# Will this change to a Trainium2 kernel pass its check?

The kernel runs 3 model parts in a row (siglip, confl, internlm) on the 8 cores of one Trainium2 chip. It is written with Tile and Bass and kept as a source tree under src/, which a build step joins into one file. The check builds it, runs it in the instruction-level simulator with the race detector on, and compares the outputs with a reference. The source before the change passes.

## The change

~~~diff
--- a/src/common/attention.py
+++ b/src/common/attention.py
@@ -4,20 +4,21 @@
 ACT = mybir.ActivationFunctionType
 AX = mybir.AxisListType
 COMBOS = 8
-PV = ((2, 3), (4, 7))
+SCORES = (0, 1, 3)
+PV = ((2, 2), (4, 7))
 def score(nc, a, s, n, i, q, k):
-    if n + i > 1:
-        nc.tensor.wait_ge(s.at_e, n + i - 1)
-    nc.tensor.matmul(a.f32(i % 2), q(i % 2, i // 2), k(i % 2), start=True, stop=True).then_inc(s.at_s, 1)
+    if n + i > 2:
+        nc.tensor.wait_ge(s.at_e, n + i - 2)
+    nc.tensor.matmul(a.f32(SCORES[i % 3]), q(i % 2, i // 2), k(i % 2), start=True, stop=True).then_inc(s.at_s, 1)
 def peak(nc, a, s, n, i):
     nc.vector.wait_ge(s.at_s, n + i + 1)
-    nc.vector.tensor_reduce(a["sm"][:, i % 4, 0:1], a.f32(i % 2), AX.X, ALU.max, negate=True).then_inc(s.at_m, 1)
+    nc.vector.tensor_reduce(a["sm"][:, i % 4, 0:1], a.f32(SCORES[i % 3]), AX.X, ALU.max, negate=True).then_inc(s.at_m, 1)
 def power(nc, a, s, n, i):
     sm = a["sm"][:, i % 4, :]
     nc.scalar.wait_ge(s.at_m, n + i + 1)
     if n + i > 2:
         nc.scalar.wait_ge(s.at_t, n + i - 2)
-    nc.scalar.activation(a["P"][:, i % 3, :], a.f32(i % 2), ACT.Exp, bias=sm[:, 0:1], accum_out=sm[:, 1:2]).then_inc(s.at_e, 1)
+    nc.scalar.activation(a["P"][:, i % 3, :], a.f32(SCORES[i % 3]), ACT.Exp, bias=sm[:, 0:1], accum_out=sm[:, 1:2]).then_inc(s.at_e, 1)
 def scale(nc, a, s, n, i):
     sm = a["sm"][:, i % 4, :]
     nc.vector.wait_ge(s.at_e, n + i + 1)
@@ -40,8 +41,8 @@
         nc.scalar.wait_ge(s.at_v, n + i - 1)
     nc.scalar.copy(a["PT"][:, i % 2, :], a.f32(5 + i % 2)).then_inc(s.at_c, 1)
 def region(a, i, dh, rows):
-    lo = rows * (i % 2)
-    return a.bank[PV[i // 4][i % 2]][lo : lo + dh, 0:256]
+    lo, col = rows * (i % 2), 0 if rows or i // 4 else 256 * (i % 2)
+    return a.bank[PV[i // 4][i % 2]][lo : lo + dh, col : col + 256]
 def weigh(nc, a, s, n, i, v, dh, rows):
     nc.tensor.wait_ge(s.at_c, n + i + 1)
     c0 = (i // 2 % 2) * 128
@@ -50,25 +51,27 @@
         x = nc.tensor.matmul(po, v(c, i % 2), a["PT"][:, i % 2, c * 128 : c * 128 + 128], start=c == 0, stop=c == 3, skip_group_check=True)
     x.then_inc(s.at_v, 1)
 def out(nc, a, s, n, i, mix, bias, dh, rows):
-    nc.vector.wait_ge(s.at_v, n + i + 1)
+    nc.vector.wait_ge(s.at_v, n + max(i, 3) + 1)
     nc.vector.tensor_scalar(mix(i % 2, i // 4), region(a, i, dh, rows), bias(i % 2), None, ALU.add).then_inc(s.at_x, 1)
 def run(nc, a, s, n, q, k, v, mix, bias, dh, rows, idle, between):
     score(nc, a, s, n, 0, q, k)
     peak(nc, a, s, n, 0)
     power(nc, a, s, n, 0)
-    score(nc, a, s, n, 1, q, k)
-    peak(nc, a, s, n, 1)
+    for i in (1, 2):
+        score(nc, a, s, n, i, q, k)
+        peak(nc, a, s, n, i)
     warm(nc, a, idle, PV[0][0])
     for i in range(COMBOS + 2):
         if i + 1 < COMBOS:
             power(nc, a, s, n, i + 1)
         if i < COMBOS:
             scale(nc, a, s, n, i)
-        if i in (5, 6):
-            out(nc, a, s, n, i - 3, mix, bias, dh, rows)
-        if i + 2 < COMBOS:
-            score(nc, a, s, n, i + 2, q, k)
-            peak(nc, a, s, n, i + 2)
+        if i == 6:
+            for j in (2, 3):
+                out(nc, a, s, n, j, mix, bias, dh, rows)
+        if i + 3 < COMBOS:
+            score(nc, a, s, n, i + 3, q, k)
+            peak(nc, a, s, n, i + 3)
         if 0 < i <= COMBOS:
             keep(nc, a, s, n, i - 1)
         if i > 1:
--- a/src/confl/attn.py
+++ b/src/confl/attn.py
@@ -3,6 +3,7 @@
 from src.confl.config import D, DH, W
 def run(nc, a, s, stream, n, outs, pieces, k0):
     nc.tensor.wait_ge(s.rot_dve, 7)
+    nc.tensor.wait_ge(s.rot_act, 4)
     rows = lambda hd: slice(64 * hd, 64 * hd + 64)
     q = lambda hd, t: a["qT"][:, hd, t * 128 : t * 128 + 128]
     k = lambda hd: a["kT"][:, 0, :]
@@ -10,8 +11,8 @@
     mix = lambda hd, h: a["mixT"][rows(hd), 0, h * 256 : h * 256 + 256]
     out = lambda h: project(nc, a, s, stream, h, outs, tuple(x + 2 * h * y for x, y in zip(pieces, (2, 1, 1))))
     half0 = out(0)
-    rest = lambda: (nc.tensor.wait_ge(s.rot_dve, 8), nc.tensor.wait_ge(s.rot_act, 4))
-    attention.run(nc, a, s, n, q, k, v, mix, lambda hd: 0.0, DH, 64, 5, {1: [rest], 8: half0[0:2], 9: half0[2:4]})
+    rest = lambda: nc.tensor.wait_ge(s.rot_dve, 8)
+    attention.run(nc, a, s, n, q, k, v, mix, lambda hd: 0.0, DH, 64, 5, {0: [rest], 8: half0[0:2], 9: half0[2:4]})
     own.seed(nc, a, s, 0, k0, W)
     mlp.down(out(1), {})
     own.seed(nc, a, s, 1, k0, W)
~~~

## Review

The diff moves attention scores from two PSUM banks to three (0, 1, 3) and packs both heads' first-half outputs into bank 2. What do the unchanged parts of src/common/attention.py, which the hunks surround, do with banks, warm-up matmuls, transposes and waits?

~~~text
$ cat -n src/common/attention.py | sed -n '1,80p'
1	from concourse import mybir
2	from src.common.warm import warm
3	ALU = mybir.AluOpType
4	ACT = mybir.ActivationFunctionType
5	AX = mybir.AxisListType
6	COMBOS = 8
7	PV = ((2, 3), (4, 7))
8	def score(nc, a, s, n, i, q, k):
9	    if n + i > 1:
10	        nc.tensor.wait_ge(s.at_e, n + i - 1)
11	    nc.tensor.matmul(a.f32(i % 2), q(i % 2, i // 2), k(i % 2), start=True, stop=True).then_inc(s.at_s, 1)
12	def peak(nc, a, s, n, i):
13	    nc.vector.wait_ge(s.at_s, n + i + 1)
14	    nc.vector.tensor_reduce(a["sm"][:, i % 4, 0:1], a.f32(i % 2), AX.X, ALU.max, negate=True).then_inc(s.at_m, 1)
15	def power(nc, a, s, n, i):
16	    sm = a["sm"][:, i % 4, :]
17	    nc.scalar.wait_ge(s.at_m, n + i + 1)
18	    if n + i > 2:
19	        nc.scalar.wait_ge(s.at_t, n + i - 2)
20	    nc.scalar.activation(a["P"][:, i % 3, :], a.f32(i % 2), ACT.Exp, bias=sm[:, 0:1], accum_out=sm[:, 1:2]).then_inc(s.at_e, 1)
21	def scale(nc, a, s, n, i):
22	    sm = a["sm"][:, i % 4, :]
23	    nc.vector.wait_ge(s.at_e, n + i + 1)
24	    nc.vector.reciprocal(sm[:, 2:3], sm[:, 1:2]).then_inc(s.at_r, 1)
25	    nc.gpsimd.wait_ge(s.at_r, n + i + 1)
26	    if n + i > 2:
27	        nc.gpsimd.wait_ge(s.at_t, n + i - 2)
28	    nc.gpsimd.tensor_scalar(a["inverse"][:, i % 3, :], a["ident"][:, :], sm[:, 2:3], None, ALU.mult).then_inc(s.at_p, 1)
29	def turn(nc, a, s, n, i):
30	    t, P, ps = nc.tensor, a["P"][:, i % 3, :], a.f32(5 + i % 2)
31	    t.wait_ge(s.at_p, n + i + 1)
32	    if n + i > 1:
33	        t.wait_ge(s.at_c, n + i - 1)
34	    for c in range(4):
35	        x = t.matmul(ps[:, c * 128 : c * 128 + 128], P[:, c * 128 : c * 128 + 128], a["inverse"][:, i % 3, :], start=True, stop=True, skip_group_check=True)
36	    x.then_inc(s.at_t, 1)
37	def keep(nc, a, s, n, i):
38	    nc.scalar.wait_ge(s.at_t, n + i + 1)
39	    if n + i > 1:
40	        nc.scalar.wait_ge(s.at_v, n + i - 1)
41	    nc.scalar.copy(a["PT"][:, i % 2, :], a.f32(5 + i % 2)).then_inc(s.at_c, 1)
42	def region(a, i, dh, rows):
43	    lo = rows * (i % 2)
44	    return a.bank[PV[i // 4][i % 2]][lo : lo + dh, 0:256]
45	def weigh(nc, a, s, n, i, v, dh, rows):
46	    nc.tensor.wait_ge(s.at_c, n + i + 1)
47	    c0 = (i // 2 % 2) * 128
48	    po = region(a, i, dh, rows)[:, c0 : c0 + 128]
49	    for c in range(4):
50	        x = nc.tensor.matmul(po, v(c, i % 2), a["PT"][:, i % 2, c * 128 : c * 128 + 128], start=c == 0, stop=c == 3, skip_group_check=True)
51	    x.then_inc(s.at_v, 1)
52	def out(nc, a, s, n, i, mix, bias, dh, rows):
53	    nc.vector.wait_ge(s.at_v, n + i + 1)
54	    nc.vector.tensor_scalar(mix(i % 2, i // 4), region(a, i, dh, rows), bias(i % 2), None, ALU.add).then_inc(s.at_x, 1)
55	def run(nc, a, s, n, q, k, v, mix, bias, dh, rows, idle, between):
56	    score(nc, a, s, n, 0, q, k)
57	    peak(nc, a, s, n, 0)
58	    power(nc, a, s, n, 0)
59	    score(nc, a, s, n, 1, q, k)
60	    peak(nc, a, s, n, 1)
61	    warm(nc, a, idle, PV[0][0])
62	    for i in range(COMBOS + 2):
63	        if i + 1 < COMBOS:
64	            power(nc, a, s, n, i + 1)
65	        if i < COMBOS:
66	            scale(nc, a, s, n, i)
67	        if i in (5, 6):
68	            out(nc, a, s, n, i - 3, mix, bias, dh, rows)
69	        if i + 2 < COMBOS:
70	            score(nc, a, s, n, i + 2, q, k)
71	            peak(nc, a, s, n, i + 2)
72	        if 0 < i <= COMBOS:
73	            keep(nc, a, s, n, i - 1)
74	        if i > 1:
75	            weigh(nc, a, s, n, i - 2, v, dh, rows)
76	            if i > COMBOS - 1:
77	                out(nc, a, s, n, i - 2, mix, bias, dh, rows)
78	        if i < COMBOS:
79	            turn(nc, a, s, n, i)
80	        for step in between.get(i, ()):
~~~

Lines 62-79 show the loop keeps score, keep, weigh and turn order, with out 2 and 3 before weigh 4. Hazards: bank 3 or bank 2 shared with another live tile, score 2 and 3 issued earlier than their q, the moved rot waits blocking, bank 2 halves under start flags, at_x consumers. Which lines pick banks?

~~~text
$ grep -rnE 'attention\.run|a\.f32\(|\.bank\b|a\.bank\[|warm\(|def f32' src
src/prologue.py:23:    ps, loaded = a.f32(7, vs.w), (s.vec_in, 16 * len(vs.loads))
src/prologue.py:63:        ps = a.f32(i, vec.w)
src/schedule.py:29:        vectors.keep(nc, a.f32(7, vs.w), a["vecS"][:, 0 : vs.w], (s.vec_pe, 2), s.vec_dve)
src/schedule.py:35:    warm(nc, a, 5, 4)
src/schedule.py:40:    warm(nc, a, 4, 4)
src/schedule.py:43:    warm(nc, a, 7, 4)
src/schedule.py:56:    warm(nc, a, 3, 4)
src/schedule.py:64:    warm(nc, a, 4, 0)
src/schedule.py:70:    warm(nc, a, 5, 4)
src/schedule.py:74:    warm(nc, a, 12, 5)
src/schedule.py:94:    warm(nc, a, 5, 2)
src/schedule.py:96:    warm(nc, a, 4, 2)
src/schedule.py:119:    warm(nc, a, 5, 2)
src/schedule.py:142:    warm(nc, a, 20, 0)
src/internlm/mix.py:6:    t, ps = nc.tensor, a.f32(7, 256)
src/internlm/mix.py:26:            x = t.matmul(a.f32(bank), a["mixI"][:, g * 128 : g * 128 + 128], a["iw_o"][:, g, cols], start=g == 0, stop=g == 1)
src/internlm/mix.py:30:        (eng.tensor_copy if n % 2 else eng.copy)(part[:, cols], a.f32(bank)).then_inc(sem, 1)
src/internlm/mix.py:39:    t, ps, recv, y2 = nc.tensor, a.f32(6, 256), flat(a["recv1"]), a["y2"]
src/internlm/spread.py:14:    nc.tensor.matmul(a.f32(BANK, 1), a["gsum"][:, :], a["mv"][:, 1, 0:1], start=True, stop=True).then_inc(s.il_pe, 1)
src/internlm/spread.py:18:    v.tensor_scalar(tot[:, 1:2], a.f32(BANK, 1), -1.0 / 256, -EPS, ALU.mult, ALU.add)
src/internlm/scores.py:8:    t, ps = nc.tensor, a.f32(2, 256)
src/internlm/scores.py:27:        x = t.transpose(a.f32(3, 256)[:, g * 128 : g * 128 + 128], a["sT"][:, g * 128 : g * 128 + 128], a["ident32"][:, :])
src/internlm/scores.py:31:    return a.bank[1][:, 256:258]
src/internlm/scores.py:33:    v, sc = a.f32(3, 256).rearrange("p (g s) -> p g s", g=2), nc.scalar
src/internlm/qkv.py:26:        return t.matmul(a.bank[bank][:, lo : lo + B], a["iw_qkv"][:, c, m * B : m * B + B], tokens.tile(a["hall1"], c, 1), start=start, stop=stop)
src/internlm/qkv.py:33:    nc.scalar.copy(a["vT"][:, :], a.f32(7, B)).then_inc(s.il_act, 1)
src/internlm/qkv.py:47:    turn(nc, a, by_group(a.f32(0, 2 * B)), by_group(a["it1"][:, :]), q).then_inc(s.il_dve, 1)
src/internlm/qkv.py:49:    turn(nc, a, a.f32(1, B), a["it2"][:, 0:B], a["rot"][:, :])
src/common/warm.py:1:def warm(nc, a, n, bank):
src/common/warm.py:4:        nc.tensor.matmul(a.f32(bank), a["ident"][:, :], zeros, start=True, stop=True, skip_group_check=True)
src/common/arena.py:12:        self.bank = [nc.alloc_psum_tensor(f"bank{i}", [128, 512], F32) for i in range(BANKS)]
src/common/arena.py:21:        return [self.t[n][(slice(None),) * len(self.t[n].shape)] for n in names] + [self.bank[b][:, :] for b in banks]
src/common/arena.py:24:    def f32(self, i, n=512):
src/common/arena.py:25:        return self.bank[i][:, 0:n]
src/common/arena.py:27:        return self.bank[i][:, :].bitcast(BF16)[:, 0:n]
src/common/mlp.py:6:    place = lambda m: a.f32((n + m) % 2, 256)[0 : sizes[m], :]
src/common/mlp.py:39:        ps, on_dve = a.f32(2 + q % 2, cols), q in dve
src/common/own.py:11:    return a.f32(BANK + h, W) if k in DIRECT[h] else a["xown"][:, h, 0:W]
src/common/own.py:15:    return a.bank[BANK + h][:, 500:502]
src/common/own.py:17:    t, ps, direct = nc.tensor, a.f32(BANK + h, W), k in DIRECT[h]
(69 lines in all)
~~~

The same lines 10, 13-17 and 52-54 tie the attention to at_e, at_m, at_v and at_x, and the confl hunk moves rot_dve and rot_act. Which lines over src/ increment or wait on rot_dve, rot_act, at_x, at_v, at_e and at_s?

~~~text
$ grep -rnE 'rot_dve|rot_act|at_x|at_v|at_e\b|at_s\b' src
src/common/attention.py:10:        nc.tensor.wait_ge(s.at_e, n + i - 1)
src/common/attention.py:11:    nc.tensor.matmul(a.f32(i % 2), q(i % 2, i // 2), k(i % 2), start=True, stop=True).then_inc(s.at_s, 1)
src/common/attention.py:13:    nc.vector.wait_ge(s.at_s, n + i + 1)
src/common/attention.py:20:    nc.scalar.activation(a["P"][:, i % 3, :], a.f32(i % 2), ACT.Exp, bias=sm[:, 0:1], accum_out=sm[:, 1:2]).then_inc(s.at_e, 1)
src/common/attention.py:23:    nc.vector.wait_ge(s.at_e, n + i + 1)
src/common/attention.py:40:        nc.scalar.wait_ge(s.at_v, n + i - 1)
src/common/attention.py:51:    x.then_inc(s.at_v, 1)
src/common/attention.py:53:    nc.vector.wait_ge(s.at_v, n + i + 1)
src/common/attention.py:54:    nc.vector.tensor_scalar(mix(i % 2, i // 4), region(a, i, dh, rows), bias(i % 2), None, ALU.add).then_inc(s.at_x, 1)
src/common/sems.py:1:LOCAL = """zero up_pe up_act dn_pe dn_act dn_dve at_s at_m at_e at_r at_p at_t
src/common/sems.py:2:at_c at_v at_x con_pool con_dve col_act fin fin1 fin2 fin3 res_in
src/common/sems.py:4:v_act v_dve res_pe res_act vec_in cst_dve vec_pe vec_dve rot_pe rot_dve
src/common/sems.py:5:rot_act tab_pe tab_dve norm_in row_in glu_pe glu_act glu_dve cv_pe cv_dve cv_tr
src/confl/attn.py:5:    nc.tensor.wait_ge(s.rot_dve, 7)
src/confl/attn.py:13:    rest = lambda: (nc.tensor.wait_ge(s.rot_dve, 8), nc.tensor.wait_ge(s.rot_act, 4))
src/confl/attn.py:21:    return mlp.steps(nc, a, s, h, pieces, D, lhs, [128], a["cw_o"], [(s.at_x, outs + 2 * h + 2)], stream.at(plan.WO), (1, 3))
src/confl/qkv.py:15:        t.wait_ge(s.rot_dve, 2)
src/confl/qkv.py:23:            h and t.wait_ge(s.rot_act, 1)
src/confl/qkv.py:31:            v.tensor_scalar(raw[:, cols], a.f32(ACC[i], 256), vec("b_k" if i else "b_q"), 1.0 if i else SCALE, ALU.add, ALU.mult).then_inc(s.rot_dve, 1)
src/confl/qkv.py:34:            nc.scalar.activation(a["vraw"][:, h, :], a.f32(ACC[2], 256), ACT.Identity, bias=vec("b_v")).then_inc(s.rot_act, 1)
src/confl/qkv.py:38:        t.wait_ge(s.rot_dve, 4 * h + i + 1)
src/confl/qkv.py:40:    t.wait_ge(s.rot_act, 2 * h + 1)
src/confl/qkv.py:45:    nc.vector.wait_ge(s.at_s, 8)
src/confl/qkv.py:58:            v.tensor_tensor(dst[:, 0, cols], raw[:, cols], t1, ALU.add).then_inc(s.rot_dve, 1)
src/confl/qkv.py:61:            v.tensor_tensor(dst[64:128, 1, cols], raw[64:128, cols], t1[64:128, :], ALU.add).then_inc(s.rot_dve, 1)
src/confl/qkv.py:63:    nc.scalar.copy(a["V"][:, 2 * h : 2 * h + 2, 0:128], a.b16(VT, 256).rearrange("p (u e) -> p u e", u=2)).then_inc(s.rot_act, 1)
src/siglip/attn.py:23:    ready = [(s.at_x, 2 * h + 1), (s.at_x, 2 * h + 2)]
~~~

The results listed bank users and semaphore sites, capped at 40 of 69, and src/confl/qkv.py lines 31-63 increment rot_dve and rot_act, line 45 waits at_s 8. Which banks do those instructions use, in which order, and does the earlier rot_act 4 wait block or guard anything?

~~~text
$ cat -n src/confl/qkv.py | sed -n '1,66p'
1	from concourse import mybir
2	from src.common import exchange, tokens
3	from src.confl import plan
4	from src.confl.config import K, SCALE
5	ALU = mybir.AluOpType
6	ACT = mybir.ActivationFunctionType
7	ACC, SWAP, VT = (0, 1, 4), (7, 2), 3
8	ORDER = ((0, 1), (1, 0))
9	def project(nc, a, s, stream, h, arrived, copies, vec, hooks={}):
10	    t, v, hall, w = nc.tensor, nc.vector, a[f"hall{h}"], a["cw_qkv"]
11	    cols = slice(h * 256, h * 256 + 256)
12	    for i in range(3):
13	        t.wait_ge(*stream.at(plan.WQ + i))
14	    if h:
15	        t.wait_ge(s.rot_dve, 2)
16	    def acc(i):
17	        return lambda c, start, stop: t.matmul(a.f32(ACC[i], 256), w[:, i, c, :], tokens.half(hall, c), start=start, stop=stop)
18	    both = exchange.chunks(nc, s, h, K, arrived, (acc(0), acc(1)))
19	    for i in range(3):
20	        if i < 2:
21	            x = next(both)
22	        else:
23	            h and t.wait_ge(s.rot_act, 1)
24	            for c in range(K):
25	                x = acc(i)(c, c == 0, c == K - 1)
26	        x.then_inc(s.rot_pe, 1)
27	        hooks.get(i, lambda: None)()
28	        if i < 2:
29	            v.wait_ge(s.rot_pe, 6 * h + i + 1)
30	            raw = a["qraw"] if i == 0 else a["kraw"]
31	            v.tensor_scalar(raw[:, cols], a.f32(ACC[i], 256), vec("b_k" if i else "b_q"), 1.0 if i else SCALE, ALU.add, ALU.mult).then_inc(s.rot_dve, 1)
32	        else:
33	            nc.scalar.wait_ge(s.rot_pe, 6 * h + 3)
34	            nc.scalar.activation(a["vraw"][:, h, :], a.f32(ACC[2], 256), ACT.Identity, bias=vec("b_v")).then_inc(s.rot_act, 1)
35	    t.wait_ge(s.dn_act, copies[0])
36	    t.wait_ge(s.dn_dve, copies[1])
37	    for i in ORDER[h]:
38	        t.wait_ge(s.rot_dve, 4 * h + i + 1)
39	        t.matmul(a.f32(SWAP[i], 256), a["swap"][:, :], (a["qraw"], a["kraw"])[i][:, cols], start=True, stop=True).then_inc(s.rot_pe, 1)
40	    t.wait_ge(s.rot_act, 2 * h + 1)
41	    for u in range(2):
42	        x = t.transpose(a.b16(VT, 256)[:, u * 128 : u * 128 + 128], a["vraw"][:, h, u * 128 : u * 128 + 128], a["ident"][:, :])
43	    x.then_inc(s.rot_pe, 1)
44	def clear(nc, a, s):
45	    nc.vector.wait_ge(s.at_s, 8)
46	    nc.vector.memset(a["qT"][64:128, 0, :], 0.0)
47	    nc.vector.memset(a["qT"][0:64, 1, :], 0.0)
48	def rotate(nc, a, s, h):
49	    v, cols = nc.vector, slice(h * 256, h * 256 + 256)
50	    for n, i in enumerate(ORDER[h]):
51	        raw, dst = ((a["qraw"], a["qT"]), (a["kraw"], a["kT"]))[i]
52	        t1 = a["rt"][:, i, :]
53	        v.wait_ge(s.rot_pe, 6 * h + 4 + n)
54	        v.tensor_tensor(t1, a.f32(SWAP[i], 256), a["sinT"][:, cols], ALU.mult)
55	        v.tensor_tensor(raw[:, cols], raw[:, cols], a["cosT"][:, cols], ALU.mult)
56	        v.drain()
57	        if i:
58	            v.tensor_tensor(dst[:, 0, cols], raw[:, cols], t1, ALU.add).then_inc(s.rot_dve, 1)
59	        else:
60	            v.tensor_tensor(dst[0:64, 0, cols], raw[0:64, cols], t1[0:64, :], ALU.add)
61	            v.tensor_tensor(dst[64:128, 1, cols], raw[64:128, cols], t1[64:128, :], ALU.add).then_inc(s.rot_dve, 1)
62	    nc.scalar.wait_ge(s.rot_pe, 6 * h + 6)
63	    nc.scalar.copy(a["V"][:, 2 * h : 2 * h + 2, 0:128], a.b16(VT, 256).rearrange("p (u e) -> p u e", u=2)).then_inc(s.rot_act, 1)
~~~

The at_x grep pointed to src/siglip/attn.py line 23 as a consumer with counts 2h+1 and 2h+2, and line 23 of the same file did not show the run call. Which dh, rows, n, idle and between lists does it pass?

~~~text
$ cat -n src/siglip/attn.py | sed -n '1,50p'
1	from src.common import attention, exchange, mlp
2	from src.siglip import chain, plan
3	from src.siglip.config import D, DH
4	def run(nc, a, s, stream):
5	    q = lambda hd, t: a["qT"][:, hd, t * 128 : t * 128 + 128]
6	    k = lambda hd: a["kT"][:, hd, :]
7	    v = lambda c, hd: a["V"][:, c, hd * DH : hd * DH + DH]
8	    mix = lambda hd, h: a["mixT"][0:DH, hd, h * 256 : h * 256 + 256]
9	    for sem in (s.qk_dve, s.qk_act, s.v_act, s.v_dve):
10	        nc.tensor.wait_ge(sem, 2)
11	    for load in (plan.BO, plan.BD):
12	        nc.tensor.wait_ge(*stream.at(load))
13	    nc.vector.wait_ge(s.norm_in, 128)
14	    nc.gpsimd.wait_ge(s.v_pe, 4)
15	    exchange.credit(nc, s, s.free, *(a[n][:] for n in ("recv0", "recv1", "hall0", "hall1")))
16	    half0 = project(nc, a, s, stream, 0)
17	    half0.insert(0, lambda: nc.gpsimd.wait_ge(s.free, exchange.ARRIVE))
18	    attention.run(nc, a, s, 0, q, k, v, mix, lambda hd: a["qkvb"][0:DH, 4 + hd : 5 + hd], DH, 0, 5, {8: half0[0:4], 9: half0[4:7]})
19	    mlp.down(project(nc, a, s, stream, 1), {})
20	    chain.collect(nc, a, s, 0)
21	def project(nc, a, s, stream, h):
22	    lhs = lambda m, u: a["mixT"][:, m, h * 256 + u * 128 : h * 256 + u * 128 + 128]
23	    ready = [(s.at_x, 2 * h + 1), (s.at_x, 2 * h + 2)]
24	    return mlp.steps(nc, a, s, h, (6 * h, 2 * h, 4 * h), D, lhs, [128, 128], a["sw_o"], ready, stream.at(plan.WO), (1, 2, 4, 5))
~~~

The grep on warm showed src/schedule.py calling it with banks between lines 35 and 142. In which order do the siglip and confl attentions and the qkv stages follow one another?

~~~text
$ cat -n src/schedule.py | sed -n '24,103p'
24	    take = lambda h: chain.handover(nc, a, s, h, 1, 288)
25	    go = lambda h, k, n: chain.settle(nc, a, s, h, k, n)
26	    out = lambda h, k: own.launch(nc, a, s, h, k, 256)
27	    keep = lambda h, k: own.save(nc, a, s, h, k, 256)
28	    def finish():
29	        vectors.keep(nc, a.f32(7, vs.w), a["vecS"][:, 0 : vs.w], (s.vec_pe, 2), s.vec_dve)
30	        for eng in (nc.scalar, nc.vector, nc.tensor):
31	            eng.wait_ge(s.vec_dve, 1)
32	    start.run(nc, a, s, stream, S("b_q"), finish)
33	    sattn.run(nc, a, s, stream)
34	    table(nc, a, ACT.Gelu_apprx_tanh, 0)
35	    warm(nc, a, 5, 4)
36	    schain.settle(nc, a, s, 0)
37	    own.launch(nc, a, s, 0, 0, 288)
38	    prologue.columns(nc, a, s, vt, vc)
39	    schain.collect(nc, a, s, 1)
40	    warm(nc, a, 4, 4)
41	    schain.settle(nc, a, s, 1)
42	    own.launch(nc, a, s, 1, 0, 288)
43	    warm(nc, a, 7, 4)
44	    for eng in (nc.scalar, nc.vector, nc.tensor):
45	        eng.wait_ge(s.vec_dve, 3)
46	    up_bias = a["vecS"][:, vs.col["b_up"] : vs.col["b_up"] + 4], S("b_up_t")
47	    sff.up(nc, a, s, stream, 0, up_bias, {})
48	    tables.loaded(nc, s, stream)
49	    tables.expand(nc, a, s, stream, a["taps"])
50	    cqkv.clear(nc, a, s)
51	    sff.down(nc, a, s, stream, 0, {})
52	    sff.up(nc, a, s, stream, 1, up_bias, {3: lambda: take(0), 4: lambda: go(0, 1, 0)})
53	    sff.down(nc, a, s, stream, 1, {1: lambda: out(0, 1)})
54	    table(nc, a, ACT.Silu, 1)
55	    tables.turn(nc, a, s)
56	    warm(nc, a, 3, 4)
57	    up1 = lambda h, hooks: ff.up(nc, a, s, stream, h, "f1", 10 + 4 * h, 2, C("b_f1up"), cplan.F1UP, hooks)
58	    down1 = lambda h, hooks: ff.down(nc, a, s, stream, h, "f1", 10 + 4 * h, (24 + 4 * h, 16 + 4 * h, 8), cplan.F1DOWN, hooks)
59	    up1(0, {2: lambda: take(1), 3: lambda: go(1, 1, 0)})
60	    down1(0, {0: lambda: out(1, 1)})
61	    nc.tensor.wait_ge(s.tab_dve, 3)
62	    key(0)
63	    nc.tensor.wait_ge(s.up_act, 14)
64	    warm(nc, a, 4, 0)
65	    up1(1, {2: lambda: got(0, 2, 0.5), 3: lambda: go(0, 2, 1)})
66	    own.launch(nc, a, s, 0, 2, 256, False)
67	    down1(1, {})
68	    own.seed(nc, a, s, 1, 2, 256)
69	    nc.tensor.wait_ge(s.kt_act, 2)
70	    warm(nc, a, 5, 4)
71	    cqkv.project(nc, a, s, stream, 0, 3, (24, 8), C1, {0: lambda: got(1, 2, 0.5, True), 1: lambda: go(1, 2, 1)})
72	    out(1, 2)
73	    cqkv.rotate(nc, a, s, 0)
74	    warm(nc, a, 12, 5)
75	    cqkv.project(nc, a, s, stream, 1, 3, (24, 8), C1)
76	    table(nc, a, ACT.Exp, 2)
77	    cqkv.rotate(nc, a, s, 1)
78	    keep(1, 2)
79	    for h in range(2):
80	        outputs.send(nc, s, full[0], a[f"y0_{h}"][:, :], h, s.yout0)
81	    attn.run(nc, a, s, stream, 8, 4, (32, 24, 8), 3)
82	    table(nc, a, ACT.Sigmoid, 3)
83	    go(0, 3, 2)
84	    own.launch(nc, a, s, 0, 3, 256, False)
85	    key(1)
86	    keep(0, 3)
87	    got(1, 3, 1.0, True)
88	    go(1, 3, 2)
89	    out(1, 3)
90	    key(2)
91	    keep(1, 3)
92	    nc.tensor.wait_ge(s.dn_act, 28)
93	    nc.tensor.wait_ge(s.dn_dve, 12)
94	    warm(nc, a, 5, 2)
95	    conv.glu(nc, a, s, stream, 0, 4, C1)
96	    warm(nc, a, 4, 2)
97	    conv.glu(nc, a, s, stream, 1, 4, C1)
98	    table(nc, a, ACT.Silu, 4)
99	    nc.tensor.wait_ge(s.kt_act, 6)
100	    conv.taps(nc, a, s)
101	    iqkv.angles(nc, a)
102	    for c in (3, 4):
103	        keys.chunk(nc, a, s, stream, c, (2, 3))
~~~

src/confl/qkv.py lines 7, 38-63 put VT on bank 3 and make the last bank 3 read rot_act 4; src/siglip/attn.py lines 23-24 pass mlp.steps the waits at_x 2h+1 and 2h+2 and, as its last argument, the tuple (1, 2, 4, 5). Does src/common/mlp.py write bank 2 after at_x 1 alone, while head 1 still lies there?

~~~text
$ cat -n src/common/mlp.py | sed -n '1,72p'
1	from concourse import mybir
2	from src.common import exchange, tokens
3	ACT = mybir.ActivationFunctionType
4	def up(nc, a, s, h, n, K, w, sizes, func, bias, arrived, loaded, hooks):
5	    t, hall, hid = nc.tensor, a[f"hall{h}"], a[f"hid{h}"]
6	    place = lambda m: a.f32((n + m) % 2, 256)[0 : sizes[m], :]
7	    def tile(m):
8	        return lambda c, start, stop: t.matmul(place(m), w(c, m), tokens.half(hall, c), start=start, stop=stop)
9	    def free(m):
10	        if n + m > 1:
11	            t.wait_ge(s.up_act, n + m - 1)
12	    t.wait_ge(*loaded)
13	    free(0)
14	    free(1)
15	    both = exchange.chunks(nc, s, h, K, arrived, (tile(0), tile(1)))
16	    for m, rows in enumerate(sizes):
17	        if m < 2:
18	            i = next(both)
19	        else:
20	            free(m)
21	            for c in range(K):
22	                i = tile(m)(c, c == 0, c == K - 1)
23	        i.then_inc(s.up_pe, 1)
24	        nc.scalar.wait_ge(s.up_pe, n + m + 1)
25	        nc.scalar.activation(hid[0:rows, m, :], place(m), func, bias=bias(m)[0:rows, 0:1]).then_inc(s.up_act, 1)
26	        hooks.get(m, lambda: None)()
27	def pieces(D):
28	    return [(u, lo, min(512, D - lo)) for u in range(2) for lo in range(0, D, 512)]
29	def steps(nc, a, s, h, n, D, lhs, sizes, w, ready, loaded, dve=(), later=None):
30	    t, part, count = nc.tensor, a[f"part{h}"], len(pieces(D)) // 2
31	    def copied(q):
32	        mine = sum(p in dve for p in range(q))
33	        return n[1] + q - mine, n[2] + mine
34	    def step(q, u, lo, cols):
35	        if q == 0:
36	            t.wait_ge(*loaded)
37	            t.wait_ge(s.dn_act, n[1])
38	            t.wait_ge(s.dn_dve, n[2])
39	        ps, on_dve = a.f32(2 + q % 2, cols), q in dve
40	        if q > 1:
41	            before = copied(q - 1)
42	            t.wait_ge(*((s.dn_dve, before[1]) if q - 2 in dve else (s.dn_act, before[0])))
43	        for m, rows in enumerate(sizes):
44	            if q == 0 or (u == 1 and lo == 0):
45	                t.wait_ge(*ready[m] if q == 0 else ready[-1])
46	            i = t.matmul(ps, lhs(m, u), w[0:rows, m, lo : lo + cols], start=m == 0, stop=m == len(sizes) - 1)
47	        i.then_inc(s.dn_pe, 1)
48	        eng = nc.vector if on_dve else nc.scalar
49	        eng.wait_ge(s.dn_pe, n[0] + q + 1)
50	        out = part[:, u, lo : lo + cols]
51	        (eng.tensor_copy(out, ps) if on_dve else eng.copy(out, ps)).then_inc(s.dn_dve if on_dve else s.dn_act, 1)
52	        if q % count == count - 1:
53	            send = lambda: scatter(nc, a, s, h, u, D, copied(q + 1))
54	            send() if later is None else later.append(send)
55	    return [lambda q=q, p=p: step(q, *p) for q, p in enumerate(pieces(D))]
56	def down(todo, hooks):
57	    for q, step in enumerate(todo):
58	        step()
59	        hooks.get(q, lambda: None)()
60	def scatter(nc, a, s, h, u, D, copies):
61	    nc.gpsimd.wait_ge(s.dn_act, copies[0])
62	    nc.gpsimd.wait_ge(s.dn_dve, copies[1])
63	    exchange.scatter(nc, s, a[f"recv{h}"][:, u : u + 1, 0:D], a[f"part{h}"][:, u : u + 1, 0:D], s.sct[h][u])
~~~

The siglip waits at src/siglip/attn.py lines 9-14 name qk_dve, qk_act, v_act, v_dve and norm_in ahead of score 0; they did not show which banks those producers read. Who increments them?

~~~text
$ grep -rnE 'qk_dve|qk_act|v_act|v_dve|v_pe\b|qk_pe|vec_dve|vec_pe|cst_dve|norm_in' src
src/prologue.py:24:    vectors.columns(nc, a, vs, a["rowS"], ps, loaded, s.vec_pe, slice(0, 18))
src/prologue.py:25:    nc.scalar.wait_ge(s.vec_pe, 1)
src/prologue.py:31:    vectors.columns(nc, a, vs, a["rowS"], ps, loaded, s.vec_pe, slice(18, None))
src/prologue.py:34:    nc.sync.wait_ge(s.vec_pe, 4)
src/prologue.py:64:        vectors.columns(nc, a, vec, a[row], ps, (sem, 16 * len(vec.loads)), s.vec_pe)
src/prologue.py:65:        vectors.keep(nc, ps, a[out][:, 0 : vec.w], (s.vec_pe, 3 + i), s.vec_dve)
src/schedule.py:29:        vectors.keep(nc, a.f32(7, vs.w), a["vecS"][:, 0 : vs.w], (s.vec_pe, 2), s.vec_dve)
src/schedule.py:31:            eng.wait_ge(s.vec_dve, 1)
src/schedule.py:45:        eng.wait_ge(s.vec_dve, 3)
src/schedule.py:109:    nc.tensor.wait_ge(s.cv_dve, 4)
src/common/sems.py:3:vec_in2 vec_in3 n1_dve n1_pe n1_evd n1_act qk_pe qk_dve qk_act v_pe
src/common/sems.py:4:v_act v_dve res_pe res_act vec_in cst_dve vec_pe vec_dve rot_pe rot_dve
src/common/sems.py:5:rot_act tab_pe tab_dve norm_in row_in glu_pe glu_act glu_dve cv_pe cv_dve cv_tr
src/common/sems.py:6:cv_act sent kt_pe kt_act il_pe il_dve il_act il_sq fold_dve il_fold
src/confl/tables.py:35:    nc.vector.wait_ge(s.norm_in, 192)
src/confl/plan.py:44:        nc.sync.dma_start(out=a["normL"][32 * g : 32 * g + 32, :, :], in_=src).then_inc(s.norm_in, 16)
src/confl/conv.py:31:        x.then_inc(s.cv_pe, 1)
src/confl/conv.py:32:        v.wait_ge(s.cv_pe, t + 1)
src/confl/conv.py:40:    v.tensor_tensor(mv[:, :, 1], mv[:, :, 1], sq, ALU.add).then_inc(s.cst_dve, 1)
src/confl/conv.py:41:    nc.gpsimd.wait_ge(s.cst_dve, 1)
src/confl/conv.py:57:        v.tensor_scalar(a["cn"][:, t, :], a.f32(CV[t], 128), tot[:, 0, t : t + 1], rs[:, t : t + 1], ALU.subtract, ALU.mult).then_inc(s.cv_dve, 1)
src/confl/conv.py:58:        nc.tensor.wait_ge(s.cv_dve, n + 1)
src/confl/conv.py:62:            nc.scalar.activation(a["mixT"][:, 0, h * 256 : h * 256 + 256], a.b16(5 + h, 256), ACT.Silu, bias=vec("b_dw"), scale=vec("g_dw")).then_inc(s.cv_act, 1)
src/confl/conv.py:65:    mlp.down(mlp.steps(nc, a, s, h, pieces, D, lhs, [128], a["cw_pw2"], [(s.cv_act, 2 - h)], stream.at(plan.PW2), (1, 3)), hooks)
src/siglip/attn.py:9:    for sem in (s.qk_dve, s.qk_act, s.v_act, s.v_dve):
src/siglip/attn.py:13:    nc.vector.wait_ge(s.norm_in, 128)
src/siglip/attn.py:14:    nc.gpsimd.wait_ge(s.v_pe, 4)
src/siglip/plan.py:24:        spread(nc.sync, a["normS"][:, i, :], g(n), s.norm_in)
src/siglip/qkv.py:8:    nc.gpsimd.wait_ge(s.vec_pe, 2)
src/siglip/qkv.py:51:        x.then_inc(s.qk_pe, 1)
src/siglip/qkv.py:61:            nc.scalar.wait_ge(s.qk_pe, 5 + g)
src/siglip/qkv.py:62:            nc.scalar.activation(a["kT"][0:DH, hd, :], ps, ACT.Identity, bias=b).then_inc(s.qk_act, 1)
src/siglip/qkv.py:64:            nc.vector.wait_ge(s.qk_pe, 5 + g)
src/siglip/qkv.py:65:            nc.vector.tensor_scalar(a["qT"][0:DH, hd, :], ps, b, SCALE, ALU.add, ALU.mult).then_inc(s.qk_dve, 1)
src/siglip/qkv.py:76:        x.then_inc(s.v_pe, 1)
src/siglip/qkv.py:77:        eng, sem = ((nc.scalar, s.v_act), (nc.vector, s.v_dve))[u % 2]
src/siglip/qkv.py:78:        eng.wait_ge(s.v_pe, u + 1)
~~~

src/common/mlp.py lines 39-46 write bank 2 at q 0, m 0 after ready[0] alone, siglip at_x 1, while head 1 of the first half now lies in bank 2; the grep pointed to src/siglip/qkv.py lines 51-78. Which banks do those lines use, and does score 2 on bank 3 follow their readers?

~~~text
$ cat -n src/siglip/qkv.py | sed -n '1,80p'
1	from concourse import mybir
2	from src.siglip import plan
3	from src.siglip.config import DH, HEADS, K, QKV, SCALE
4	ALU = mybir.AluOpType
5	ACT = mybir.ActivationFunctionType
6	BANKS = (4, 7, 5, 6)
7	def clear(nc, a, s):
8	    nc.gpsimd.wait_ge(s.vec_pe, 2)
9	    for n in ("sw_o", "qT", "kT", "mixT"):
10	        x = nc.gpsimd.memset(a[n][64:128, :, :], 0.0)
11	    x.then_inc(s.zero, 1)
12	FOLD = (6, 6, 2)
13	def fold(nc, a, s, stream, part):
14	    t, w, ps, bias = nc.tensor, a["sw_qkv"], a.f32(FOLD[part], 6), a["biasA"]
15	    t.wait_ge(s.col_act, 1)
16	    t.wait_ge(*stream.at(plan.WQ + part))
17	    if part == 2:
18	        t.wait_ge(s.n1_evd, 3)
19	    for hd in range(HEADS):
20	        out = ps[0:DH, 2 * part + hd : 2 * part + hd + 1]
21	        for c in range(K):
22	            x = t.matmul(out, w[:, part, c, hd * DH : hd * DH + DH], bias[:, c : c + 1], start=c == 0, stop=c == K - 1, skip_group_check=True)
23	    part and x.then_inc(s.fold_pe, 1)
24	def scale(nc, a, s, stream, i):
25	    nc.vector.wait_ge(s.col_act, 1)
26	    nc.vector.wait_ge(*stream.at(plan.WQ + i))
27	    gain = a["gainA"][:, :].unsqueeze(2).broadcast_to([128, K, QKV])
28	    nc.vector.tensor_tensor(a["sg_qkv"][:, i, :, :], a["sw_qkv"][:, i, :, :], gain, ALU.mult).then_inc(s.fold_w, 1)
29	def scale_k(nc, a, s, stream):
30	    nc.scalar.wait_ge(s.col_act, 1)
31	    nc.scalar.wait_ge(*stream.at(plan.WK))
32	    for c in range(K):
33	        x = nc.scalar.activation(a["sg_qkv"][:, 1, c, :], a["sw_qkv"][:, 1, c, :], ACT.Copy, scale=a["gainA"][:, c : c + 1])
34	    x.then_inc(s.fold_k, 1)
35	def biases(nc, a, s, cols, v):
36	    part = slice(4, 6) if v else slice(0, 4)
37	    nc.vector.wait_ge(s.fold_pe, 1 + v)
38	    nc.vector.tensor_tensor(a["qkvb"][0:DH, part], a.f32(FOLD[2 * v], 6)[0:DH, part], cols[0:DH, part], ALU.add).then_inc(s.fold_dve, 1)
39	def keys(nc, a, s, h):
40	    t, h1, w = nc.tensor, a["h1"], a["sg_qkv"]
41	    t.wait_ge(s.n1_act, 2 * h + 2)
42	    t.wait_ge(s.n1_evd, 2 * h + 2)
43	    for g in range(4):
44	        i, hd = g // 2, g % 2
45	        t.wait_ge(*((s.fold_w, 1), (s.fold_k, 1))[i])
46	        if g == 3 and h == 0:
47	            t.wait_ge(s.fold_dve, 1)
48	        ps = a.f32(BANKS[g])[0:DH, h * 256 : h * 256 + 256]
49	        for c in range(K):
50	            x = t.matmul(ps, w[:, i, c, hd * DH : hd * DH + DH], h1[:, c, h * 256 : h * 256 + 256], start=c == 0, stop=c == K - 1, skip_group_check=True)
51	        x.then_inc(s.qk_pe, 1)
52	def keep(nc, a, s):
53	    nc.vector.wait_ge(s.fold_dve, 1)
54	    for eng in (nc.vector, nc.scalar, nc.tensor):
55	        eng.wait_ge(s.zero, 1)
56	    for g in range(4):
57	        i, hd = g // 2, g % 2
58	        ps, b = a.f32(BANKS[g])[0:DH, :], a["qkvb"][0:DH, g : g + 1]
59	        if i:
60	            nc.scalar.wait_ge(s.fold_dve, 1)
61	            nc.scalar.wait_ge(s.qk_pe, 5 + g)
62	            nc.scalar.activation(a["kT"][0:DH, hd, :], ps, ACT.Identity, bias=b).then_inc(s.qk_act, 1)
63	        else:
64	            nc.vector.wait_ge(s.qk_pe, 5 + g)
65	            nc.vector.tensor_scalar(a["qT"][0:DH, hd, :], ps, b, SCALE, ALU.add, ALU.mult).then_inc(s.qk_dve, 1)
66	def values(nc, a, s):
67	    t, h1, w = nc.tensor, a["h1"], a["sg_qkv"]
68	    t.wait_ge(s.fold_w, 2)
69	    t.wait_ge(s.fold_dve, 2)
70	    for u in range(4):
71	        ps = a.f32((u + 2) % 4, QKV)
72	        if u == 2:
73	            t.wait_ge(s.res_act, 2)
74	        for c in range(K):
75	            x = t.matmul(ps, h1[:, c, u * 128 : u * 128 + 128], w[:, 2, c, :], start=c == 0, stop=c == K - 1)
76	        x.then_inc(s.v_pe, 1)
77	        eng, sem = ((nc.scalar, s.v_act), (nc.vector, s.v_dve))[u % 2]
78	        eng.wait_ge(s.v_pe, u + 1)
79	        (eng.tensor_copy if u % 2 else eng.copy)(a["V"][:, u, 0:QKV], ps).then_inc(sem, 1)
~~~

The at_x 1 wait covers out 2 but not out 3, so what remains is DVE order: out 3 stands ahead of scale 7, whose at_r leads through at_p to turn 7 ahead of half0[0]. Do the docs say whether a later DVE instruction's increment proves earlier ones finished?

~~~text
$ grep -rnE '[Rr]ace|in order|in-order|program order|drain|zero region|pending|same bank' docs
(library or docs, not printed)
~~~

src/siglip/qkv.py lines 70-79 use banks 2, 3, 0, 1 and their v_act and v_dve copies reach 2 before score 0, so siglip bank 3 is clear. Which file in the library source decides whether a later increment on an engine orders its earlier accesses in the race detector?

~~~text
$ grep -rnE 'race.?detect|RaceDetect|vector.?clock|happens.?before|same.engine|in program order|pending.?zero|zero.?region' lib/concourse
(library or docs, not printed)
~~~

The grep pointed to lib/concourse/race_detector.pyi lines 75-241, without showing the order rule. src/confl/qkv.py lines 60-61 leave one DVE write uncounted before the rot_dve increment that the tensor engine awaits. Do the class comments say whether a later increment likewise publishes an earlier DVE read, as at_r of scale 7 must for out 3?

~~~text
$ cat -n lib/concourse/race_detector.pyi | sed -n '105,180p'
(library or docs, not printed)
~~~

Those stub lines describe DMA rings and barriers and did not state the order rule for DVE reads. The open question is whether the check accepts the indirect order that now protects head 1 in bank 2.

## Verdict

1. The change gives scores banks 0, 1, 3 and puts both first-half outputs in bank 2.
2. Score reuse: score i awaits at_e n+i-2, hence exp i-3; exp awaited at_m of the peak. sm column 0 repeats after four combos, also covered.
3. Bank 3 before: siglip values (qkv.py 70-79) are awaited through v_dve 2 at attn.py 9-10. Confl VT is read by the copy at qkv.py 63, rot_act 4, now awaited first; schedule.py 77 places it before attn.run at 81, so nothing blocks. rest at step 0 follows score 3 and precedes score 4, the first to need query half 1.
4. Bank 2 halves: out 2 and 3 await weigh 3 and precede weigh 4. Siglip qkv.py 48-50 and 58 already fill two column halves in turn and read both. Confl uses separate partitions; that start spares the others is likely.
5. Greatest risk: mlp.py 39-46 overwrites bank 2 in siglip after at_x 1, covering only out 2. But out 3 precedes scale 7 on DVE; at_r 8, at_p 8 and turn 7 stand before half0[0] at step 8. qkv.py 60-61 relies on a later DVE increment covering an earlier write; for a read this is likely, not read in the library, so weighed as open. Turn 7 likewise covers exp 5 and 7. Confl awaits at_x 6, both outs.
6. Likely outcome: passes.

Forecast: passes.

## The check

~~~text
tile_stack_siglip_confl_internlm.py: 41 modules, 1532 lines
Relative error of output 0 in the simulator: 3.649e-03
Relative error of output 1 in the simulator: 4.975e-03
Relative error of output 2 in the simulator: 6.490e-03
1 passed
~~~

## What the pass rests on

The changed kernel passed with three small relative errors, so the indirect order for bank 2 was accepted, though the pass does not show which link mattered. Does moving outs 2 and 3 from step 6 to step 7, behind scale 7, leave the siglip projection's first write on bank 2 unordered with the read by out 3?

In siglip the at_x 1 wait before the first half0 matmul on bank 2 covers out 2 alone, while out 3 reads columns 256 to 511 of the same bank. The place of both outs at step 6, ahead of scale 7 on DVE, lets at_r 8, at_p 8 and turn 7 order out 3 before that matmul. At step 7 both outs stand behind scale 7, so that chain no longer includes out 3, and the first projection matmul should race with its read.

~~~diff
--- a/src/common/attention.py
+++ b/src/common/attention.py
@@ -66,7 +66,7 @@
             power(nc, a, s, n, i + 1)
         if i < COMBOS:
             scale(nc, a, s, n, i)
-        if i == 6:
+        if i == 7:
             for j in (2, 3):
                 out(nc, a, s, n, j, mix, bias, dh, rows)
         if i + 3 < COMBOS:
~~~

The race detector likely raises RaceCondition on bank2 in the siglip attention, between the DVE tensor_scalar of out at src/common/attention.py and the tensor matmul at src/common/mlp.py line 46.

~~~text
tile_stack_siglip_confl_internlm.py: 41 modules, 1532 lines
E   concourse.bass_interp.WorkerRaceCondition: Worker process crashed during simulation: 1 (exit code 1), 2 (exit code 1), 3 (exit code 1), 4 (exit code 1), 5 (exit code 1), 6 (exit code 1), 7 (exit code 1), 8 (exit code 1)
E   Worker 1 raised bass_rust.PsumBankConflict: PSUM bank conflict (core 0): PE WRITE(bank2) and the earlier DVE READ(bank2) both use PSUM bank 2, partitions 0-31, and nothing orders them: the earlier instruction is DVE instruction #79 and engine PE is only synchronized with DVE instructions through #78. Two engines may not access one 2048-byte PSUM bank within the same 32-partition quadrant at the same time, reads included and whether or not their bytes overlap (here partitions 0-71 on DVE and 0-127 on PE): the bank is one single-ported RAM per partition and the hardware does not arbitrate. On trn2 the NEFF runs to completion and NRT reports TRAINIUM_NC_ERROR_TYPE_PSUM_COLLISION (NRT_EXEC_COMPLETED_WITH_ERR, code 1004), a colliding read can return corrupted data and a colliding Activation or DVE write is mostly dropped; measured for every pairing of a PE write, an Activation read or write and a DVE read or write in one block, clean across quadrants and across banks. Order the two with a semaphore wait, or put them on different banks. (neuron-cc's scheduler fences such pairs, in a pa
E   Prior Instruction I-982 : DVE TensorScalarPtr wait:S[at_v]>=4 out=[dt.bfloat16@timed_kernel/mixT_151_set+512:[[1024, 72], [1, 256]]] in=[dt.float32@bank2_set+256:[[512, 72], [1, 256]], dt.float32@timed_kernel/qkvb_109_set+5:[[6, 72], [1, 1]]] op0=AluOpType.add reverse0=False op1=AluOpType.bypass reverse1=False apply_transpose=False is_tensor_scalar_addr=False is_scalar_tensor_tensor=False is_tensor_tensor_scan=False negate_second_output=False  update:S[at_x]++1 layer=timed_kernel
E   Current Instruction I-1012 :  PE Matmult wait:S[at_x]>=1 out=[dt.float32@bank2_set:[[512, 128], [1, 512]]] in=[dt.bfloat16@timed_kernel/sw_o_191_set:[[2304, 128], [1, 512]], dt.bfloat16@timed_kernel/mixT_151_set:[[1024, 128], [1, 128]]] start_tensor_calc=True stop_tensor_calc=False tile_size=(128, 128) tile_position=(0, 0)  layer=timed_kernel
E   Prior READ AP: PhysicalAccessPattern(ap=[[512, 72], [1, 256]], offset=256, dtype=dt.float32, dynamic_ap_info=None, memref='bank2', memsetref='bank2_set', shape_register=None, bass_ap=None)
E   Current WRITE AP: PhysicalAccessPattern(ap=[[512, 128], [1, 512]], offset=0, dtype=dt.float32, dynamic_ap_info=None, memref='bank2', memsetref='bank2_set', shape_register=None, bass_ap=None)
E   Prior Instruction Traceback:
E     File "test_sim_stack_siglip_confl_internlm.py", line 1161, in test_tile_stack_siglip_confl_internlm
E       _rtest()
E     File "test_sim_stack_siglip_confl_internlm.py", line 867, in test_tile_stack_siglip_confl_internlm
E       _ret = tile_stack_siglip_confl_internlm_kernel(tc, ins, outs)
E     File "src/main.py:6, in tile_stack_siglip_confl_internlm_kernel
E       schedule__run(tc, ins, outs)
E     File "src/schedule.py:173, in schedule__run
E       schedule__blocks(nc, a, s, stream, vs, vc, vt, full)
E     File "src/schedule.py:33, in schedule__blocks
E       siglip_attn__run(nc, a, s, stream)
E     File "src/siglip/attn.py:18, in siglip_attn__run
E       common_attention__run(nc, a, s, 0, q, k, v, mix, lambda hd: a["qkvb"][0:siglip_config__DH, 4 + hd : 5 + hd], siglip_config__DH, 0, 5, {8: half0[0:4], 9: half0[4:7]})
E     File "src/common/attention.py:71, in common_attention__run
E       common_attention__out(nc, a, s, n, j, mix, bias, dh, rows)
E     File "src/common/attention.py:55, in common_attention__out
E       nc.vector.tensor_scalar(mix(i % 2, i // 4), common_attention__region(a, i, dh, rows), bias(i % 2), None, common_attention__ALU.add).then_inc(s.at_x, 1)
E   Current Instruction Traceback:
E     File "test_sim_stack_siglip_confl_internlm.py", line 1161, in test_tile_stack_siglip_confl_internlm
E       _rtest()
E     File "test_sim_stack_siglip_confl_internlm.py", line 867, in test_tile_stack_siglip_confl_internlm
E       _ret = tile_stack_siglip_confl_internlm_kernel(tc, ins, outs)
E     File "src/main.py:6, in tile_stack_siglip_confl_internlm_kernel
E       schedule__run(tc, ins, outs)
E     File "src/schedule.py:173, in schedule__run
E       schedule__blocks(nc, a, s, stream, vs, vc, vt, full)
E     File "src/schedule.py:33, in schedule__blocks
E       siglip_attn__run(nc, a, s, stream)
E     File "src/siglip/attn.py:18, in siglip_attn__run
E       common_attention__run(nc, a, s, 0, q, k, v, mix, lambda hd: a["qkvb"][0:siglip_config__DH, 4 + hd : 5 + hd], siglip_config__DH, 0, 5, {8: half0[0:4], 9: half0[4:7]})
E     File "src/common/attention.py:84, in common_attention__run
E       step()
E     File "src/common/mlp.py:55, in <lambda>
E       return [lambda q=q, p=p: step(q, *p) for q, p in enumerate(common_mlp__pieces(D))]
E     File "src/common/mlp.py:46, in step
E       i = t.matmul(ps, lhs(m, u), w[0:rows, m, lo : lo + cols], start=m == 0, stop=m == len(sizes) - 1)
E   (The other workers' errors are in this exception's `raised`, and on stderr.)
1 failed
~~~

## Why

In siglip, out 3 (src/common/attention.py) now reads head 1 from bank 2, and the first projection matmul (src/common/mlp.py line 46) writes that bank after at_x 1, which covers out 2 alone. In the version that passed, out 3 stood ahead of scale 7 on DVE, and at_r 8, at_p 8 and turn 7 led from there to the matmul. With both outs moved behind scale 7, worker 1 raised PsumBankConflict: the read was DVE instruction 79, and PE was synchronized with DVE only through 78. The runs do not isolate the score, max(i, 3) and confl waits.

In these runs the first siglip projection write to bank 2 held where each out reading that bank in siglip was ordered before it, and failed where out 3 was not.

Read before the verdict: src/common/attention.py:1-80, src/confl/qkv.py:1-66, src/siglip/attn.py:1-50, src/schedule.py:24-103, src/common/mlp.py:1-72, src/siglip/qkv.py:1-80, lib/concourse/race_detector.pyi:105-180.
